# Will this change to a Trainium2 kernel pass its check?

The kernel runs 3 model parts in a row (lintf, moonenc, read2) on the 8 cores of one Trainium2 chip. It is written with Tile and Bass and kept as a source tree under src/, which a build step joins into one file. The check builds it, runs it in the instruction-level simulator with the race detector on, and compares the outputs with a reference. The source before the change passes.

## The change

~~~diff
--- a/src/moonenc/config.py
+++ b/src/moonenc/config.py
@@ -8,5 +8,6 @@
 ROW = 64
 PE_A, AC_A, DV_A, PO_A = 5, 5, 12, 3
 PE_B, AC_B, DV_B = 4, 1, 5
-PE_C, AC_C, DV_C, PO_C = 9, 6, 9, 1
+PE_C, AC_C, DV_C, PO_C = 9, 8, 7, 5
+SECOND = (7, 0)
 
--- a/src/moonenc/mlp.py
+++ b/src/moonenc/mlp.py
@@ -1,4 +1,4 @@
-from src.common import banks, mm, warm
+from src.common import banks, mm, norm, warm
 from src.common.names import AF, OP, P
 from src.common.stream import RING
 from src.moonenc import config as C
@@ -7,33 +7,49 @@
 def wait_load(K, name):
     n = N["m." + name]
     K.pe.wait_ge(K.ring[n % RING], 16 * (n // RING + 1))
+def in_two(K, n, *ready):
+    pool, M, T = K.pool, K.m, K.mm
+    hi, lo = M.xs[n]
+    for semaphore, count in ready:
+        pool.wait_ge(semaphore, count)
+    pool.tensor_copy(hi[:], M.x[:]).then_inc(T.poC, 1)
+    pool.wait_ge(T.poC, 2 + 2 * n)
+    pool.tensor_tensor(lo[:], M.x[:], hi[:], OP.subtract).then_inc(T.poC, 1)
+def opened(K, n):
+    K.pe.wait_ge(K.mm.poC, 3 + 2 * n)
+    return [(K.c.ident[: C.OWN, : C.OWN], x[:]) for x in K.m.xs[n]]
 def merge(K, l, meanwhile):
-    pe, dve, M, T = K.pe, K.dve, K.m, K.mm
-    pe0, dv0 = l * C.PE_C, l * C.DV_C
+    pe, act, dve, M, T = K.pe, K.act, K.dve, K.m, K.mm
+    pe0, ac0, dv0 = l * C.PE_C, l * C.AC_C, l * C.DV_C
+    acc = banks.bank(K.pairs, 1)[: C.OWN, : C.D]
+    if l == 0:
+        pe.wait_ge(K.lm.y, 1)
+    mm.chain(pe, acc, [(K.c.ident[: C.OWN, : C.OWN], M.x0)] if l == 0 else opened(K, 1), stop=False)
     pe.wait_ge(T.land_mix[l], 16)
     x = M.mixA[:].rearrange("p s e -> p (s e)").rearrange("p (c b) -> p b c", b=4)
     for n in range(2):
         out = banks.half(K.pairs, 6 * n)
         mm.turn(pe, K.c.ident, [(out[: C.KP, b * C.OWN : (b + 1) * C.OWN], x[:, 2 * n + b, :]) for b in range(2)]).then_inc(T.peC, 1)
-    for n, engine in enumerate((dve, K.act)):
+    for n, engine in enumerate((dve, act)):
         src, dst = banks.half(K.pairs, 6 * n)[: C.KP, : 2 * C.OWN], M.mT[:, 2 * n : 2 * n + 2, :].rearrange("p b t -> p (b t)")
         engine.wait_ge(T.peC, pe0 + n + 1)
         if n == 0:
             dve.tensor_copy(dst, src).then_inc(T.dvC, 1)
         else:
-            K.act.activation(dst, src, AF.Copy).then_inc(T.acC, 1)
+            act.activation(dst, src, AF.Copy).then_inc(T.acC, 1)
     wait_load(K, f"wo{l}")
-    warm.spin(pe, K.c.ident, banks.bank(K.pairs, 1), 1)
     pe.wait_ge(T.dvC, dv0 + 1)
-    pe.wait_ge(T.acC, l * C.AC_C + 1)
-    acc = banks.bank(K.pairs, 1)[: C.OWN, : C.D]
-    mm.chain(pe, acc, [(M.mT[:, b, :], M.w["o"][:, b, :]) for b in range(C.KB)]).then_inc(T.peC, 1)
+    pe.wait_ge(T.acC, ac0 + 1)
+    mm.chain(pe, acc, [(M.mT[:, b, :], M.w["o"][:, b, :]) for b in range(C.KB)], start=False).then_inc(T.peC, 1)
     dve.wait_ge(T.peC, pe0 + 3)
-    dve.tensor_tensor(M.x[:], acc, M.x0 if l == 0 else M.x[:], OP.add).then_inc(T.dvC, 1)
-    dve.wait_ge(T.dvC, dv0 + 2)
+    norm.moments(dve, M.st, acc, C.D).then_inc(T.dvC, 1)
+    act.wait_ge(T.dvC, dv0 + 2)
+    act.activation(M.x[:], acc, AF.Copy).then_inc(T.acC, 1)
     meanwhile()
-    normed.rows(K, M.x[:], T.dvC, T.poC, l * C.PO_C, dv0 + 2)
-    normed.turned(K, M.hM, C.GAIN + 2 * l + 1, 1, T.peC, T.acC, T.dvC, pe0 + 3, l * C.AC_C + 1, dv0 + 2)
+    normed.rows(K, M.x[:], T.dvC, T.poC, l * C.PO_C, dv0 + 1, (T.acC, ac0 + 2))
+    if l == 0:
+        in_two(K, 0, (T.acC, ac0 + 2))
+    normed.turned(K, M.hM, C.GAIN + 2 * l + 1, 1, T.peC, T.acC, T.dvC, pe0 + 3, ac0 + 2, dv0 + 1)
 def hidden(K, l):
     pe, act, M, T = K.pe, K.act, K.m, K.mm
     for name in (f"up{l}0", f"up{l}1", f"b_up{l}"):
@@ -45,7 +61,7 @@
         for n in range(count):
             for b in normed.ORDER:
                 if m + n == 0:
-                    normed.wait_block(K, b, T.acC, T.dvC, l * C.AC_C + 1, l * C.DV_C + 2)
+                    normed.wait_block(K, b, T.acC, T.dvC, l * C.AC_C + 2, l * C.DV_C + 1)
                 k = C.KP + (b == C.KB - 1)
                 w = M.up[:k, b, :].rearrange("p (c m) -> p m c", m=C.HB)[:, m + n, :]
                 out = acc[:, n * C.OWN : (n + 1) * C.OWN]
@@ -58,18 +74,25 @@
     act.preload_act_table(AF.Exp)
 def second(K, l):
     pe, dve, M, T = K.pe, K.dve, K.m, K.mm
-    acc = banks.bank(K.pairs, 0)[: C.OWN, : C.D]
+    acc = banks.bank(K.pairs, C.SECOND[l])[: C.OWN, : C.D]
     row = slice(C.ROW, C.ROW + 1)
     wait_load(K, "b_dn")
     mm.chain(pe, acc, [(K.c.ones[row, : C.OWN], K.c.rows[row, l * C.D : (l + 1) * C.D])], stop=False)
+    if l == 0:
+        mm.chain(pe, acc, opened(K, 0), start=False, stop=False)
     for n in range(2):
         wait_load(K, f"dn{l}{n}")
     m = 0
     for g, count in enumerate(C.UP):
-        pe.wait_ge(T.acC, l * C.AC_C + 4 + g)
+        pe.wait_ge(T.acC, l * C.AC_C + 5 + g)
         last = mm.chain(pe, acc, [(M.hid[:, m + n, :], M.dn[:, m + n, :]) for n in range(count)], start=False, stop=g == 2)
         m += count
     last.then_inc(T.peC, 1)
     dve.wait_ge(T.peC, l * C.PE_C + 9)
-    dve.tensor_tensor(M.x[:] if l == 0 else M.y[:], acc, M.x[:], OP.add).then_inc(T.dvC, 1)
+    if l:
+        dve.tensor_tensor(M.y[:], acc, M.x[:], OP.add).then_inc(T.dvC, 1)
+def kept(K):
+    K.act.wait_ge(K.mm.dvA, C.DV_A + 3)
+    K.act.activation(K.m.x[:], banks.bank(K.pairs, C.SECOND[0])[: C.OWN, : C.D], AF.Copy).then_inc(K.mm.acC, 1)
+    in_two(K, 1, (K.mm.acC, C.AC_C), (K.lm.out_b, 16 * 2))
 
--- a/src/moonenc/normed.py
+++ b/src/moonenc/normed.py
@@ -1,18 +1,16 @@
 from src.common import banks, mm, norm
 from src.common.names import AF, OP
 from src.moonenc import config as C
-def rows(K, x, dv, po, po0, dv0, meanwhile=None):
+def rows(K, x, dv, po, po0, dv0, ready):
     dve, pool, M = K.dve, K.pool, K.m
     var = M.mv[:, 1:2]
-    norm.moments(dve, M.st, x, C.D).then_inc(dv, 1)
     dve.wait_ge(dv, dv0 + 1)
     dve.bn_aggr(M.mv[:], M.st[:]).then_inc(dv, 1)
     dve.wait_ge(dv, dv0 + 2)
     dve.tensor_scalar(var, var, C.EPS, None, OP.add).then_inc(dv, 1)
     pool.wait_ge(dv, dv0 + 3)
     norm.inverse(pool, M.rstd[:], var, K.c.half[: C.OWN]).then_inc(po, 1)
-    if meanwhile:
-        meanwhile()
+    dve.wait_ge(*ready)
     dve.wait_ge(po, po0 + 1)
     norm.center(dve, M.xh[:], x, M.mv[:, 0:1], M.rstd[:]).then_inc(dv, 1)
 def centered(K, x, dv, po, dv0):
--- a/src/moonenc/plan.py
+++ b/src/moonenc/plan.py
@@ -10,6 +10,7 @@
         z = Zone(nc, "wo", "m")
         self.qkvA = z.put("qkvA", [P, 6, 156], BF, at=12288)
         self.mixA = z.put("mixA", [OWN, 8, 52], BF)
+        late = z.put("hi1", [OWN, D], BF, at=8448), z.put("lo1", [OWN, D], BF)
         z = Zone(nc, "keep", "m", span=21696)
         self.x0 = y[:, :D]
         self.x = z.put("x", [OWN, D], F32)
@@ -21,6 +22,9 @@
         self.kT = z.put("kT", [P, 768], BF)
         self.tmp = z.put("tmp", [OWN, 4, 2, 8, 16], F32)
         z.at -= 4096
+        at = z.at
+        self.xs = [(z.put("hi0", [OWN, D], BF), z.put("lo0", [OWN, D], BF)), late]
+        z.at = at
         self.pr = z.put("pr", [P, 2, 768], BF)
         self.pT = z.put("pT", [P, 2, 6, P], BF)
         self.mix = z.put("mix", [P, 6, 52], BF)
--- a/src/moonenc/program.py
+++ b/src/moonenc/program.py
@@ -21,9 +21,15 @@
         e.wait_ge(T.vec, 6)
     fill.wait_all(K, K.pe, WINDOWS[0].stop)
     for l in range(2):
-        K.dve.wait_ge(K.lm.y if l == 0 else T.dvC, 1 if l == 0 else C.DV_C)
-        normed.centered(K, M.x0 if l == 0 else M.x[:], T.dvA, T.poA, l * C.DV_A)
+        x = M.x0
+        if l == 0:
+            K.dve.wait_ge(K.lm.y, 1)
+        else:
+            x = banks.bank(K.pairs, C.SECOND[0])[: C.OWN, : C.D]
+        normed.centered(K, x, T.dvA, T.poA, l * C.DV_A)
         project.scaled(K, l)
+        if l:
+            mlp.kept(K)
         if l == 0:
             late.window(K, LC.LATE_WINDOWS[0])
             spin(4, 2)
@@ -43,6 +49,7 @@
             fill.free(K)
             fill.window(K, WINDOWS[3])
             fill.wait_all(K, K.pe, WINDOWS[3].stop)
+            K.pe.wait_ge(T.acC, C.AC_C)
         attend.run(K, l)
         if l == 0:
             late.window(K, LC.LATE_WINDOWS[2])
--- a/src/read2/config.py
+++ b/src/read2/config.py
@@ -6,7 +6,7 @@
 _WINDOWS = (
     ((5, "act"), (6, "dve"), (5, "act")),
     ((2, "act"), (3, "dve"), (2, "act")),
-    ((5, "act"), (7, "act")),
+    ((5, "act"), (6, "act")),
     ((5, "act"), (7, "act"), (6, "act"), (5, "dve"), (7, "dve"), (6, "dve")),
     ((5, "act"), (7, "act"), (6, "act"), (5, "act")),
     ((5, "act"), (7, "act"), (6, "act"), (4, "dve"), (5, "dve"), (7, "dve")),
--- a/src/read2/program.py
+++ b/src/read2/program.py
@@ -4,7 +4,7 @@
 def enter(K):
     def spin(count):
         warm.spin(K.pe, K.c.ident, banks.bank(K.pairs, 3), count)
-    K.dve.wait_ge(K.mm.dvC, 18)
+    K.dve.wait_ge(K.mm.dvC, 15)
     mlp.enter(K)
     fill.window(K, WINDOWS[5])
     spin(3)
~~~

## Review

The diff rewrites merge, second and adds kept and in_two in src/moonenc/mlp.py, and changes rows in src/moonenc/normed.py, whose unseen remainder holds centered, turned and wait_block. Which semaphores and counts do centered, turned and wait_block use, and what guards their reads of x?

~~~text
$ cat -n src/moonenc/normed.py | sed -n '1,75p'
1	from src.common import banks, mm, norm
2	from src.common.names import AF, OP
3	from src.moonenc import config as C
4	def rows(K, x, dv, po, po0, dv0, meanwhile=None):
5	    dve, pool, M = K.dve, K.pool, K.m
6	    var = M.mv[:, 1:2]
7	    norm.moments(dve, M.st, x, C.D).then_inc(dv, 1)
8	    dve.wait_ge(dv, dv0 + 1)
9	    dve.bn_aggr(M.mv[:], M.st[:]).then_inc(dv, 1)
10	    dve.wait_ge(dv, dv0 + 2)
11	    dve.tensor_scalar(var, var, C.EPS, None, OP.add).then_inc(dv, 1)
12	    pool.wait_ge(dv, dv0 + 3)
13	    norm.inverse(pool, M.rstd[:], var, K.c.half[: C.OWN]).then_inc(po, 1)
14	    if meanwhile:
15	        meanwhile()
16	    dve.wait_ge(po, po0 + 1)
17	    norm.center(dve, M.xh[:], x, M.mv[:, 0:1], M.rstd[:]).then_inc(dv, 1)
18	def centered(K, x, dv, po, dv0):
19	    dve, pool, M = K.dve, K.pool, K.m
20	    mean, var = M.mv[:, 0:1], M.mv[:, 1:2]
21	    norm.moments(dve, M.st, x, C.D).then_inc(dv, 1)
22	    dve.wait_ge(dv, dv0 + 1)
23	    dve.bn_aggr(M.mv[:], M.st[:]).then_inc(dv, 1)
24	    dve.wait_ge(dv, dv0 + 2)
25	    dve.tensor_scalar(M.xh[:], x, mean, None, OP.subtract).then_inc(dv, 1)
26	    dve.tensor_scalar(var, var, C.EPS, None, OP.add).then_inc(dv, 1)
27	    pool.wait_ge(dv, dv0 + 4)
28	    norm.inverse(pool, M.rstd[:], var, K.c.half[: C.OWN]).then_inc(po, 1)
29	def turned(K, out, gain, pair, pe, ac, dv, pe0, ac0, dv0, rows=4):
30	    x = K.m.xh[:].rearrange("p (c b) -> p b c", b=4)
31	    K.pe.wait_ge(dv, dv0 + rows)
32	    for n in range(2):
33	        bank = banks.half(K.pairs, 2 * pair + n)
34	        pairs = [(bank[: C.KP, b * C.OWN : (b + 1) * C.OWN], x[:, 2 * n + b, :]) for b in range(2)]
35	        mm.turn(K.pe, K.c.ident, pairs).then_inc(pe, 1)
36	    for n, engine, mark in ((0, K.dve, dv), (1, K.act, ac)):
37	        bank = banks.half(K.pairs, 2 * pair + n)
38	        engine.wait_ge(pe, pe0 + n + 1)
39	        for b in range(2):
40	            src, dst = bank[: C.KP, b * C.OWN : (b + 1) * C.OWN], out[: C.KP, 2 * n + b, :]
41	            at = gain + 4 * (2 * n + b)
42	            g = K.c.cols[: C.KP, at : at + 1]
43	            if n == 0:
44	                K.dve.tensor_scalar(dst, src, g, None, OP.mult).then_inc(mark, 1)
45	            else:
46	                K.act.activation(dst, src, AF.Copy, scale=g).then_inc(mark, 1)
47	ORDER = (0, 2, 1, 3)
48	def wait_block(K, b, ac, dv, ac0, dv0):
49	    K.pe.wait_ge(dv if b < 2 else ac, dv0 + 5 + b if b < 2 else ac0 + b - 1)
~~~

Lines 1 to 49 of src/moonenc/normed.py show that centered waits for nothing before its moments, that turned waits for dv0+rows on dv (rows is 4 by default), and that wait_block uses dv0+5+b and ac0+b-1. From the program.py hunk: in which order do the layers, fill windows, spins and merges run, and what stands between second of layer 0 and attend.run of layer 1?

~~~text
$ cat -n src/moonenc/program.py | sed -n '1,80p'
1	from src.common import banks, warm
2	from src.lintf import config as LC
3	from src.lintf import late
4	from src.moonenc import attend, mlp, normed, project
5	from src.moonenc import config as C
6	from src.read2 import fill
7	from src.read2.config import WINDOWS
8	def prepare(K):
9	    K.pool.memset(K.m.hM[96:, 3, :], 1.0).then_inc(K.mm.vec, 1)
10	    for n, t in enumerate((K.m.qT, K.m.kT)):
11	        K.pool.wait_ge(K.mm.vec, 3 + n)
12	        K.pool.memset(t[:], 0.0).then_inc(K.mm.vec, 1)
13	def run(K):
14	    M, T = K.m, K.mm
15	    def spin(bank, count):
16	        warm.spin(K.pe, K.c.ident, banks.bank(K.pairs, bank), count)
17	    for n, sends in (("ready", 1), ("mix", 1), ("h", 4), ("p", 4)):
18	        K.pool.wait_ge(getattr(K.lm, "out_" + n), 16 * sends)
19	    K.pool.sem_inc(T.vec, 1)
20	    for e in (K.pe, K.act, K.dve):
21	        e.wait_ge(T.vec, 6)
22	    fill.wait_all(K, K.pe, WINDOWS[0].stop)
23	    for l in range(2):
24	        K.dve.wait_ge(K.lm.y if l == 0 else T.dvC, 1 if l == 0 else C.DV_C)
25	        normed.centered(K, M.x0 if l == 0 else M.x[:], T.dvA, T.poA, l * C.DV_A)
26	        project.scaled(K, l)
27	        if l == 0:
28	            late.window(K, LC.LATE_WINDOWS[0])
29	            spin(4, 2)
30	        else:
31	            fill.window(K, WINDOWS[2])
32	            spin(4, 1)
33	        normed.turned(K, M.hT, C.GAIN + 2 * l, 0, T.peA, T.acA, T.dvA, l * C.PE_A, l * C.AC_A, l * C.DV_A, rows=3)
34	        spin(4, 2)
35	        project.sums(K, l)
36	        project.turn_by_position(K, l)
37	        if l == 0:
38	            late.window(K, LC.LATE_WINDOWS[1])
39	            spin(0, 6)
40	            late.send(K, 0)
41	            late.wait_all(K, K.pe, LC.LATE_WINDOWS[1].stop)
42	        else:
43	            fill.free(K)
44	            fill.window(K, WINDOWS[3])
45	            fill.wait_all(K, K.pe, WINDOWS[3].stop)
46	        attend.run(K, l)
47	        if l == 0:
48	            late.window(K, LC.LATE_WINDOWS[2])
49	            fill.window(K, WINDOWS[1])
50	            mlp.merge(K, l, lambda: (late.window(K, LC.LATE_WINDOWS[3]), spin(0, 5), fill.wait_all(K, K.pe, WINDOWS[1].stop)))
51	            late.send(K, 1)
52	            late.wait_all(K, K.pe, 12)
53	        else:
54	            late.total(K, 1)
55	            spin(0, 3)
56	            mlp.merge(K, l, lambda: (fill.window(K, WINDOWS[4]), spin(0, 2), K.pe.wait_ge(K.lm.y, 3)))
57	            fill.wait_all(K, K.pe, WINDOWS[4].stop)
58	        mlp.hidden(K, l)
59	        mlp.second(K, l)
~~~

The order of calls for normed.py is known from the previous lines, but the memory side of the diff is not. From the plan.py hunk: which tiles lie in the wo and keep zones at 8448 and after tmp, what type have y and x0, and where do the names hi0, lo0, hi1 and lo1 fall?

~~~text
$ cat -n src/moonenc/plan.py | sed -n '1,75p'
1	from src.common.arena import Zone
2	from src.common.names import BF, F32, P
3	from src.moonenc.config import D, HB, HID, KB, KP, OWN
4	class Plan:
5	    def __init__(self, nc, y):
6	        z = Zone(nc, "turnw", "m")
7	        self.w = {n: z.put("w" + n, [KP, KB, D], BF) for n in "qkvo"}
8	        self.up = z.put("up", [KP + 1, KB, HID], BF)
9	        self.dn = z.put("dn", [P, HB, D], BF)
10	        z = Zone(nc, "wo", "m")
11	        self.qkvA = z.put("qkvA", [P, 6, 156], BF, at=12288)
12	        self.mixA = z.put("mixA", [OWN, 8, 52], BF)
13	        z = Zone(nc, "keep", "m", span=21696)
14	        self.x0 = y[:, :D]
15	        self.x = z.put("x", [OWN, D], F32)
16	        self.xh = z.put("xh", [OWN, D], BF)
17	        self.hT = z.put("hT", [KP, KB, OWN], BF)
18	        self.hM = z.put("hM", [KP + 1, KB, OWN], BF)
19	        self.qkv = z.put("qkv", [OWN, 8, 3, 52], BF)
20	        self.qT = z.put("qT", [P, 768], BF)
21	        self.kT = z.put("kT", [P, 768], BF)
22	        self.tmp = z.put("tmp", [OWN, 4, 2, 8, 16], F32)
23	        z.at -= 4096
24	        self.pr = z.put("pr", [P, 2, 768], BF)
25	        self.pT = z.put("pT", [P, 2, 6, P], BF)
26	        self.mix = z.put("mix", [P, 6, 52], BF)
27	        self.mT = z.put("mT", [KP, KB, OWN], BF)
28	        self.hid = z.put("hid", [P, HB, OWN], BF)
29	        self.y = z.put("y", [OWN, D], BF)
30	        self.st = z.put("st", [OWN, 1, 6], F32)
31	        self.mv = z.put("mv", [OWN, 2], F32)
32	        self.rstd = z.put("rstd", [OWN, 1], F32)
33	        self.rq = z.put("rq", [OWN, 1], F32)
34	        self.turn = z.put("turn", [OWN, 2, 2, 16], F32)
35	        self.nm = z.put("nm", [P, 6], F32)
36	        self.rs = z.put("rs", [P, 6], F32)
37	NAMES = ("peA", "acA", "dvA", "poA", "peB", "acB", "dvB", "sc", "mx", "ex", "tn", "evd", "eva", "va", "peC", "acC", "dvC", "poC", "vec")
38	class Marks:
39	    def __init__(self, tc):
40	        for n in NAMES:
41	            setattr(self, n, tc.alloc_semaphore("m_" + n))
42	        self.land_qkv = [tc.alloc_semaphore(f"m_land_qkv{l}", fresh=True) for l in range(2)]
43	        self.land_qkv0, self.land_qkv1 = self.land_qkv
44	        self.land_v = [tc.alloc_semaphore(f"m_land_v{l}", fresh=True) for l in range(2)]
45	        self.land_mix = [tc.alloc_semaphore(f"m_land_mix{l}", fresh=True) for l in range(2)]
46	        self.land_mix0, self.land_mix1 = self.land_mix
47	        self.out_qkv0, self.out_qkv1, self.out_mix0, self.out_mix1 = (tc.alloc_semaphore(f"m_out{n}") for n in range(4))
~~~

The lines of src/moonenc/program.py put fill.window(K, WINDOWS[2]) and WINDOWS[3] of layer 1 between kept and the new wait on T.acC. The plan.py hunk puts hi0 and lo0 over tmp and pr. Open hazards: bank 7, bank 6, y as x0, the wo bytes at 8448, tmp and pr, counts of acC, dvC, poC. Which banks does each window of src/read2/config.py use?

~~~text
$ cat -n src/read2/config.py | sed -n '1,40p'
1	D, WIDE, EXTRA, HID, OWN, EPS = 576, 416, 160, 192, 16, 1e-6
2	KB, KP = 6, 96
3	GROUPS, TILES = 6, 8
4	HALF = 288
5	SLOT = (1, 2, 3, 0, 4, 5)
6	_WINDOWS = (
7	    ((5, "act"), (6, "dve"), (5, "act")),
8	    ((2, "act"), (3, "dve"), (2, "act")),
9	    ((5, "act"), (7, "act")),
10	    ((5, "act"), (7, "act"), (6, "act"), (5, "dve"), (7, "dve"), (6, "dve")),
11	    ((5, "act"), (7, "act"), (6, "act"), (5, "act")),
12	    ((5, "act"), (7, "act"), (6, "act"), (4, "dve"), (5, "dve"), (7, "dve")),
13	    ((6, "act"), (7, "dve"), (6, "act")),
14	    ((6, "act"), (7, "act"), (4, "dve")),
15	)
16	_BLOCKS = [(g, b) for g in range(6) for b in range(4)]
17	UNITS = _BLOCKS[:12] + [(0, 4), (1, 4), (2, 4)] + _BLOCKS[12:16] + [(3, 4)] + _BLOCKS[16:20] + [(4, 4)] + _BLOCKS[20:] + [(5, 4)]
18	FILL = sum(_WINDOWS, ())
19	_ENDS = [sum(map(len, _WINDOWS[: n + 1])) for n in range(len(_WINDOWS))]
20	WINDOWS = [range(end - len(w), end) for w, end in zip(_WINDOWS, _ENDS)]
~~~

Plan and program lines left open which PE and evacuation order the windows have. From the name fill in src/moonenc/program.py: which semaphores does a window wait for before it writes its bank, which engine empties it, and what do fill.free and fill.wait_all do?

~~~text
$ cat -n src/read2/fill.py | sed -n '1,60p'
1	from src.common import banks, gaps, mm
2	from src.common.names import AF, P
3	from src.common.stream import RING
4	from src.read2 import config as C
5	from src.order import N
6	def wait_all(K, engine, units):
7	    engine.wait_ge(K.rm.fd, gaps.count(C.FILL, units, "dve"))
8	    engine.wait_ge(K.rm.fa, gaps.count(C.FILL, units, "act"))
9	def free(K):
10	    K.pool.wait_ge(K.lm.out_b, 16 * 2)
11	    K.pool.sem_inc(K.mm.vec, 1)
12	    for e in (K.act, K.dve):
13	        e.wait_ge(K.mm.vec, 7)
14	def turns(K, units):
15	    pe, R = K.pe, K.r
16	    for u in units:
17	        g, b = C.UNITS[u]
18	        for w in gaps.before(C.FILL, u):
19	            by = C.FILL[w][1]
20	            pe.wait_ge(K.rm.fd if by == "dve" else K.rm.fa, gaps.count(C.FILL, w + 1, by))
21	        load = N[f"r.tab{g}"]
22	        pe.wait_ge(K.ring[load % RING], 16 * (load // RING + 1))
23	        out = banks.half(K.pairs, C.FILL[u][0])
24	        if b < 4:
25	            pairs = [(out[:, t * P : (t + 1) * P], R.tab[:, g * C.TILES + t, b * P : (b + 1) * P]) for t in range(C.TILES)]
26	        else:
27	            pairs = [(out[64 * (t // 4) : 64 * (t // 4) + 64, (t % 4) * P : (t % 4 + 1) * P], R.tab[:, g * C.TILES + t, 512:]) for t in range(C.TILES)]
28	        mm.turn(pe, K.c.ident, pairs).then_inc(K.rm.fp, 1)
29	def out(K, units, engine):
30	    R = K.r
31	    for u in units:
32	        if C.FILL[u][1] != engine:
33	            continue
34	        g, b = C.UNITS[u]
35	        src = banks.half(K.pairs, C.FILL[u][0])
36	        dst, src = (R.tabT[:, C.SLOT[g], b, :], src) if b < 4 else (R.tab4[:, g, :], src[:, :512])
37	        if engine == "dve":
38	            K.dve.wait_ge(K.rm.fp, u + 1)
39	            K.dve.tensor_copy(dst, src).then_inc(K.rm.fd, 1)
40	        else:
41	            K.act.wait_ge(K.rm.fp, u + 1)
42	            K.act.activation(dst, src, AF.Copy).then_inc(K.rm.fa, 1)
43	def window(K, units):
44	    turns(K, units)
45	    out(K, units, "act")
46	    out(K, units, "dve")
~~~

The plan.py hunk places hi1 at 8448 in the zone wo and lo1 after it, and line 14 of plan.py takes x0 from y. From these names: which other tiles lie in the zone wo, where is y made and with which type, and which lines increment lm.y or wait for out_b?

~~~text
$ grep -rnE '"wo"|out_b\b|lm\.y\b|T\.y\b|Plan\(|[^a-z]y = |class Zone|out_\" \+|\.y\[|"turnw"|\.y,' src
src/schedule.py:25:    K.l, K.lm = LintfPlan(nc), LintfMarks(tc)
src/schedule.py:26:    K.m, K.mm = MoonencPlan(nc, K.l.y), MoonencMarks(tc)
src/schedule.py:27:    K.r, K.rm = Read2Plan(nc, K.m.y), Read2Marks(tc)
src/schedule.py:39:    exchange.gather(K.pool, y0[:, :, :], K.l.y[:], K.rm.land_y0, K.rm.sent, "R p f -> S R p f")
src/schedule.py:40:    exchange.gather(K.pool, y1[:, :, :], K.m.y[:], K.rm.land_y1, K.rm.sent, "R p f -> S R p f")
src/schedule.py:52:    results = [K.l.y, K.m.y]
src/schedule.py:58:    y = [nc.dram_tensor(f"y{n}_all", [8, 96, width], BF) for n, width in ((0, 1024), (1, 416))]
src/schedule.py:77:            K.pool.wait_ge(getattr(K.mm, "out_" + n), 16 * sends)
src/common/arena.py:8:_lay([("const", 6656), ("turnw", 37440), ("table", 55296), ("read", 13120),
src/common/arena.py:9:      ("wo", 16384), ("mlp", 16384), ("qkv", 8192), ("x", 12288), ("norm", 12288), ("hid", 6144), ("keep", 28256)])
src/common/arena.py:11:class Zone:
src/moonenc/mlp.py:74:    dve.tensor_tensor(M.x[:] if l == 0 else M.y[:], acc, M.x[:], OP.add).then_inc(T.dvC, 1)
src/moonenc/plan.py:6:        z = Zone(nc, "turnw", "m")
src/moonenc/plan.py:10:        z = Zone(nc, "wo", "m")
src/moonenc/plan.py:29:        self.y = z.put("y", [OWN, D], BF)
src/moonenc/program.py:18:        K.pool.wait_ge(getattr(K.lm, "out_" + n), 16 * sends)
src/moonenc/program.py:24:        K.dve.wait_ge(K.lm.y if l == 0 else T.dvC, 1 if l == 0 else C.DV_C)
src/moonenc/program.py:56:            mlp.merge(K, l, lambda: (fill.window(K, WINDOWS[4]), spin(0, 2), K.pe.wait_ge(K.lm.y, 3)))
src/read2/mlp.py:26:    dve.tensor_tensor(R.h1[:, : C.WIDE], R.y, R.gain[:, 0, : C.WIDE], OP.mult)
src/read2/mlp.py:27:    dve.tensor_tensor(R.h1[:, C.WIDE :], R.y[:, : C.EXTRA], R.gain[:, 0, C.WIDE :], OP.mult).then_inc(T.dv, 1)
src/read2/mlp.py:30:    inverse_rms(K, R.y, R.y[:, : C.EXTRA], 1)
src/read2/mlp.py:88:    mm.chain(pe, z[:, 0, :], [(one, R.y[:, : C.HALF])], stop=False)
src/read2/mlp.py:89:    mm.chain(pe, z[:, 1, :cut], [(one, R.y[:, C.HALF :])], stop=False)
src/read2/mlp.py:90:    mm.chain(pe, z[:, 1, cut:], [(one, R.y[:, : C.EXTRA])], start=False, stop=False)
src/read2/plan.py:20:        z = Zone(nc, "wo", "r")
src/read2/plan.py:24:        self.y = y[:OWN]
src/read2/plan.py:25:        z = Zone(nc, "turnw", "r")
src/read2/fill.py:10:    K.pool.wait_ge(K.lm.out_b, 16 * 2)
src/lintf/mlp.py:74:    dve.tensor_tensor(L.y[:, : C.NEXT], banks.bank(K.pairs, 2)[:96, : C.NEXT], L.x2[:, : C.NEXT], OP.add).then_inc(M.y, 1)
src/lintf/plan.py:12:        self.wo = zone("wo").put("wo", [P, 8, 1024], BF)
src/lintf/plan.py:19:        self.part = zone("wo").put("part", [P, 6, 1024], BF)
src/lintf/plan.py:37:        self.y = z.put("y", [96, 1024], BF)
src/lintf/plan.py:43:NAMES = ("pe1", "ac1", "dv1", "po1", "pe2", "ac2", "dv2", "pe3", "ac3", "dv3", "po3", "up", "hid", "dn", "pd", "pa", "sm", "bp", "bd", "ba", "bs", "y", "ready", "out_ready", "out_mix", "out_h", "out_p", "out_b")
src/lintf/late.py:28:    exchange.scatter(pool, L.got[:, tiles, at], L.part[:, tiles, at], mark, M.out_b, "R (S r) i c -> S (R r) i c", r=16)
src/lintf/late.py:40:        dve.tensor_tensor(L.y[:, at], acc, L.x2[:, at], OP.add).then_inc(M.y, 1)
~~~

Windows of src/read2/config.py use bank 7 in window 3, and fill.py lines 18 to 20 wait through gaps.before; arena.py shows wo as a zone shared with part (lintf/plan.py:19) and read2/plan.py:20; lintf/plan.py:37 makes y BF. From banks.bank in the diff: who uses banks 0, 1, 6 and 7, across project, attend and lintf?

~~~text
$ grep -rnE 'banks\.[a-z]+\(|def (half|bank|pair|before|count)|LATE_WINDOWS =|_LATE|LATE = ' src
src/schedule.py:23:    K.pairs, K.ring, K.c = banks.place(nc), stream.ring(tc), Consts(nc)
src/common/banks.py:4:def bank(pairs, k):
src/common/banks.py:6:def half(pairs, k):
src/common/gaps.py:1:def count(table, units, engine):
src/common/gaps.py:3:def before(table, u):
src/moonenc/mlp.py:16:        out = banks.half(K.pairs, 6 * n)
src/moonenc/mlp.py:19:        src, dst = banks.half(K.pairs, 6 * n)[: C.KP, : 2 * C.OWN], M.mT[:, 2 * n : 2 * n + 2, :].rearrange("p b t -> p (b t)")
src/moonenc/mlp.py:26:    warm.spin(pe, K.c.ident, banks.bank(K.pairs, 1), 1)
src/moonenc/mlp.py:29:    acc = banks.bank(K.pairs, 1)[: C.OWN, : C.D]
src/moonenc/mlp.py:41:    warm.spin(pe, K.c.ident, banks.bank(K.pairs, 6), 2)
src/moonenc/mlp.py:44:        acc = banks.bank(K.pairs, 4 + g)
src/moonenc/mlp.py:61:    acc = banks.bank(K.pairs, 0)[: C.OWN, : C.D]
src/moonenc/project.py:24:        out = banks.bank(K.pairs, 2 + n)[: C.OWN, : C.D]
src/moonenc/project.py:39:    v = banks.bank(K.pairs, 4)[: C.OWN, : C.D].rearrange("p (h e) -> p h e", e=C.E)
src/moonenc/normed.py:33:        bank = banks.half(K.pairs, 2 * pair + n)
src/moonenc/normed.py:37:        bank = banks.half(K.pairs, 2 * pair + n)
src/moonenc/attend.py:8:    k0, k1, q0, q1 = (banks.half(K.pairs, n)[:52] for n in (4, 5, 7, 6))
src/moonenc/attend.py:48:    out = banks.half(K.pairs, 4 + i % 2)
src/moonenc/attend.py:52:    T, src, dst = K.mm, banks.half(K.pairs, 4 + i % 2)[:, :768], K.m.pT[:, i % 2].rearrange("p t q -> p (t q)")
src/moonenc/attend.py:68:    out = banks.bank(K.pairs, 6)[:, i * 52 : (i + 1) * 52]
src/moonenc/attend.py:76:    out = banks.bank(K.pairs, 6)[:, :312].rearrange("p (i e) -> p i e", e=52)
src/moonenc/attend.py:82:        warm.spin(K.pe, K.c.ident, banks.bank(K.pairs, 7), count)
src/moonenc/program.py:16:        warm.spin(K.pe, K.c.ident, banks.bank(K.pairs, bank), count)
src/read2/readout.py:7:    a, b = (banks.half(K.pairs, n) for n in (2, 3))
src/read2/readout.py:57:    out = banks.half(K.pairs, 4 + g % 2)
src/read2/mlp.py:40:    turned = [banks.half(K.pairs, n)[: C.KP, :384] for n in range(2)]
src/read2/mlp.py:51:    acc = banks.bank(K.pairs, 2)
src/read2/mlp.py:63:    out = banks.half(K.pairs, 3)[: C.KP, :256]
src/read2/mlp.py:73:        acc = banks.bank(K.pairs, 4 + n)[:, : C.HALF]
src/read2/fill.py:23:        out = banks.half(K.pairs, C.FILL[u][0])
src/read2/fill.py:35:        src = banks.half(K.pairs, C.FILL[u][0])
src/read2/program.py:6:        warm.spin(K.pe, K.c.ident, banks.bank(K.pairs, 3), count)
src/read2/combine.py:23:    out = banks.bank(K.pairs, 2)[:, : C.OWN]
src/read2/combine.py:33:        acc = banks.bank(K.pairs, n)[: C.OWN, : C.HALF]
src/lintf/norm1.py:10:    psum = banks.half(K.pairs, 5)
src/lintf/norm1.py:50:        out = banks.half(K.pairs, b)[:, :768].rearrange("p (j i c) -> p j i c", j=2, i=3)
src/lintf/norm1.py:58:        src = banks.half(K.pairs, j // 2)[:, (j % 2) * C.HALF : (j % 2 + 1) * C.HALF]
src/lintf/mix.py:12:    out = banks.half(K.pairs, KTURN[g])
src/lintf/mix.py:29:            out = banks.bank(K.pairs, SCORES[g][h])[:, i * P : (i + 1) * P]
src/lintf/mix.py:36:    src = banks.bank(K.pairs, SCORES[g][h])[:, : 3 * P].rearrange("p (i t) -> p i t", t=P)
(65 lines in all)
~~~

The name late stands in src/moonenc/program.py, and late.py:28 of src/lintf increments out_b; whether late.window, send or total touch bank 1, bank 7 or the part bytes at 8448 is still open. In which banks do late windows write, and what orders them?

~~~text
$ cat -n src/lintf/late.py | sed -n '1,60p'
1	from src.common import banks, exchange, gaps, mm
2	from src.common.names import AF, OP, P
3	from src.lintf import config as C
4	def columns(n):
5	    return slice(C.NEXT + C.LATE_N * n, C.NEXT + C.LATE_N * (n + 1))
6	def window(K, units):
7	    pe, act, dve, L, M = K.pe, K.act, K.dve, K.l, K.lm
8	    for u in units:
9	        i, at = u // 2, columns(u % 2)
10	        for w in gaps.before(C.LATE, u):
11	            by = C.LATE[w][1]
12	            pe.wait_ge(M.bd if by == "dve" else M.ba, gaps.count(C.LATE, w + 1, by))
13	        acc = banks.bank(K.pairs, C.LATE[u][0])[:, : C.LATE_N]
14	        mm.chain(pe, acc, [(L.hid[:, m, i * P : (i + 1) * P], L.wd[:, m, at]) for m in range(4)]).then_inc(M.bp, 1)
15	        if C.LATE[u][1] == "dve":
16	            dve.wait_ge(M.bp, u + 1)
17	            dve.tensor_copy(L.part[:, i, at], acc).then_inc(M.bd, 1)
18	        else:
19	            act.wait_ge(M.bp, u + 1)
20	            act.activation(L.part[:, i, at], acc, AF.Copy).then_inc(M.ba, 1)
21	def send(K, half):
22	    pool, L, M = K.pool, K.l, K.lm
23	    pool.wait_ge(K.mm.land_qkv0, 16)
24	    pool.wait_ge(M.bd, gaps.count(C.LATE, 6 * half + 6, "dve"))
25	    pool.wait_ge(M.ba, gaps.count(C.LATE, 6 * half + 6, "act"))
26	    tiles, at = slice(3 * half, 3 * half + 3), slice(C.NEXT, C.D)
27	    mark = M.land_b1 if half else M.land_b0
28	    exchange.scatter(pool, L.got[:, tiles, at], L.part[:, tiles, at], mark, M.out_b, "R (S r) i c -> S (R r) i c", r=16)
29	def total(K, pair):
30	    pe, dve, L, M, c = K.pe, K.dve, K.l, K.lm, K.c
31	    pe.wait_ge(M.land_b0, 16)
32	    pe.wait_ge(M.land_b1, 16)
33	    row = slice(C.ROW_D, C.ROW_D + 1)
34	    for n in range(2):
35	        at = columns(n)
36	        pairs = [(c.ones[row, :96], c.rows[row, at])] + [(c.pick[:, 80 - 16 * i : 176 - 16 * i], L.got[:, i, at]) for i in range(6)]
37	        acc = banks.bank(K.pairs, 2 * pair + n)[:96, : C.LATE_N]
38	        mm.chain(pe, acc, pairs).then_inc(M.bs, 1)
39	        dve.wait_ge(M.bs, n + 1)
40	        dve.tensor_tensor(L.y[:, at], acc, L.x2[:, at], OP.add).then_inc(M.y, 1)
41	def wait_all(K, engine, units):
42	    engine.wait_ge(K.lm.bd, gaps.count(C.LATE, units, "dve"))
43	    engine.wait_ge(K.lm.ba, gaps.count(C.LATE, units, "act"))
~~~

The zone wo appears at src/read2/plan.py:20, after src/moonenc/plan.py:10, so the diff's late tiles at 8448 may meet tiles of read2 that windows 2 to 4 write. Which tiles does read2 put in the zone wo, and which bytes do they cover?

~~~text
$ cat -n src/read2/plan.py | sed -n '1,55p'
1	from src.common.arena import ZONES, Zone
2	from src.common.names import BF, F32, P
3	from src.read2.config import D, GROUPS, HID, KB, KP, OWN, TILES
4	class Plan:
5	    READOUT = ("stA", "pkA", "finA", "h2T", "pr", "pT", "o", "pack", "raw", "nm", "al", "gs", "stat", "cf", "cs", "small", "wide", "mixer", "fin")
6	    def __init__(self, nc, y):
7	        z = Zone(nc, "read", "r")
8	        self.gu = z.put("gu", [KP, KB, 2 * HID], BF)
9	        self.wd = z.put("wd", [KP, 2, D], BF)
10	        self.gain = z.put("gain", [OWN, 2, D], BF)
11	        self.h1A = z.put("h1A", [P, D], BF)
12	        self.ptA = z.put("ptA", [P, D], BF)
13	        self.h2A = z.put("h2A", [P, D], BF)
14	        self.rsA = z.put("rsA", [P, 2], F32)
15	        self.rmsA = z.put("rmsA", [P, 1], F32)
16	        self.stA = z.put("stA", [OWN, 8, 2], F32)
17	        self.tab = Zone(nc, "table", "r").put("tab", [P, GROUPS * TILES, D], BF)
18	        span = sum(ZONES[n][1] for n in ("mlp", "qkv", "x", "norm"))
19	        self.tabT = Zone(nc, "mlp", "r", span=span).put("tabT", [P, GROUPS, 4, 1024], BF)
20	        z = Zone(nc, "wo", "r")
21	        self.tab4 = z.put("tab4", [P, GROUPS, 512], BF)
22	        self.pkA = z.put("pkA", [P, D], BF)
23	        self.finA = z.put("finA", [P, D], BF)
24	        self.y = y[:OWN]
25	        z = Zone(nc, "turnw", "r")
26	        self.h1 = z.put("h1", [OWN, D], BF)
27	        self.hT = z.put("hT", [KP, KB, P], BF)
28	        self.th = z.put("th", [P, HID], F32)
29	        self.hid = z.put("hid", [P, HID], BF)
30	        self.hidT = z.put("hidT", [KP, 2, P], BF)
31	        self.part = z.put("part", [P, D], BF)
32	        self.h2 = z.put("h2", [OWN, D], BF)
33	        self.h2T = z.put("h2T", [P, 5, P], BF)
34	        self.pr = z.put("pr", [P, 2, 1024], BF)
35	        self.pT = z.put("pT", [P, 2, TILES, P], BF)
36	        self.o = z.put("o", [P, 2, D // 2], F32)
37	        self.pack = z.put("pack", [P, D], BF)
38	        self.st = z.put("st", [OWN, 2, 6], F32)
39	        self.mv = z.put("mv", [OWN, 2], F32)
40	        self.ms = z.put("ms", [OWN, 1], F32)
41	        self.rstd = z.put("rstd", [OWN, 1], F32)
42	        self.rs = z.put("rs", [OWN, 2], F32)
43	        self.raw = z.put("raw", [P, 8], F32)
44	        self.nm = z.put("nm", [P, 8], F32)
45	        self.al = z.put("al", [P, 8], F32)
46	        self.gs = z.put("gs", [P, 8], F32)
47	        self.stat = z.put("stat", [P, 2], F32)
48	        self.cf = z.put("cf", [OWN, 8], F32)
49	        self.cs = z.put("cs", [OWN, 8], F32)
50	        self.small = z.put("small", [OWN, 8], F32)
51	        self.wide = z.put("wide", [OWN, 8, OWN], BF)
52	        self.mixer = z.put("mixer", [P, OWN], BF)
53	        self.fin = z.put("fin", [OWN, D], BF)
54	NAMES = ("pe", "ac", "dv", "po", "fp", "fd", "fa", "sc", "mx", "ex", "tn", "ev", "va", "tot", "acc", "peC", "acC", "dvC", "sent")
55	LANDS = ("h1", "rs", "pt0", "pt1", "h2", "rms", "st", "pk0", "pk1", "fin", "y0", "y1")
~~~

Plan of read2 ends finA at 6144 + 1152 + 1152 = 8448, so late stays free of read2; late.py lines 22 to 28 show out_b from send alone in that file. From gaps.before, C.LATE and acC: which banks does LATE hold, what does gaps.before return, and which lines increment acC or wait on mm.dvC or mm.acC?

~~~text
$ grep -rnE '^ *\(*\([0-9], "|LATE = |LATE_WINDOWS =|mm\.(dvC|acC|poC)|then_inc\(T\.(acC|dvC|poC)|then_inc\(T\.(dvA|poA)|table\[|in table|m\.x\b|SECOND|normed\.rows|land_mix|out_b' src
src/common/gaps.py:2:    return sum(e == engine for _, e in table[:units])
src/common/gaps.py:4:    return [w for w in range(u) if table[w][0] == table[u][0]][-1:]
src/order.py:8:    ("lm", "land_mix", 16), ("lm", "out_mix", 16), "m.up00", "m.up01", "m.b_up0",
src/order.py:12:    ("mm", "land_mix0", 16), ("mm", "out_mix0", 16), "r.tab2", "r.tab3",
src/order.py:15:    ("mm", "land_mix1", 16), ("mm", "out_mix1", 16), "r.gate", "r.up", "r.wd", "r.tab5",
src/moonenc/mlp.py:13:    pe.wait_ge(T.land_mix[l], 16)
src/moonenc/mlp.py:22:            dve.tensor_copy(dst, src).then_inc(T.dvC, 1)
src/moonenc/mlp.py:24:            K.act.activation(dst, src, AF.Copy).then_inc(T.acC, 1)
src/moonenc/mlp.py:32:    dve.tensor_tensor(M.x[:], acc, M.x0 if l == 0 else M.x[:], OP.add).then_inc(T.dvC, 1)
src/moonenc/mlp.py:35:    normed.rows(K, M.x[:], T.dvC, T.poC, l * C.PO_C, dv0 + 2)
src/moonenc/mlp.py:56:        act.activation(dst, acc[:, : count * C.OWN], AF.Gelu_apprx_tanh).then_inc(T.acC, 1)
src/moonenc/mlp.py:74:    dve.tensor_tensor(M.x[:] if l == 0 else M.y[:], acc, M.x[:], OP.add).then_inc(T.dvC, 1)
src/moonenc/project.py:50:        dve.tensor_tensor(M.tmp[:, n], src[:, part], table, OP.mult).then_inc(T.dvA, 1)
src/moonenc/project.py:53:        dve.tensor_tensor(dst[:, n], M.tmp[:, 2 * n], M.tmp[:, 2 * n + 1], op).then_inc(T.dvA, 1)
src/moonenc/plan.py:45:        self.land_mix = [tc.alloc_semaphore(f"m_land_mix{l}", fresh=True) for l in range(2)]
src/moonenc/plan.py:46:        self.land_mix0, self.land_mix1 = self.land_mix
src/moonenc/attend.py:79:    exchange.scatter(pool, M.mixA[:], M.mix[:], T.land_mix[l], getattr(T, f"out_mix{l}"), "R (S r) i e -> S (i r) R e", r=16)
src/read2/config.py:7:    ((5, "act"), (6, "dve"), (5, "act")),
src/read2/config.py:8:    ((2, "act"), (3, "dve"), (2, "act")),
src/read2/config.py:9:    ((5, "act"), (7, "act")),
src/read2/config.py:10:    ((5, "act"), (7, "act"), (6, "act"), (5, "dve"), (7, "dve"), (6, "dve")),
src/read2/config.py:11:    ((5, "act"), (7, "act"), (6, "act"), (5, "act")),
src/read2/config.py:12:    ((5, "act"), (7, "act"), (6, "act"), (4, "dve"), (5, "dve"), (7, "dve")),
src/read2/config.py:13:    ((6, "act"), (7, "dve"), (6, "act")),
src/read2/config.py:14:    ((6, "act"), (7, "act"), (4, "dve")),
src/read2/fill.py:10:    K.pool.wait_ge(K.lm.out_b, 16 * 2)
src/read2/loads.py:15:        out[f"r.tab{g}"] = R.tab[:, tiles, :], table[:, tiles, :]
src/read2/program.py:7:    K.dve.wait_ge(K.mm.dvC, 18)
src/read2/combine.py:9:    dve.tensor_reduce(least, minus, AX.X, OP.min).then_inc(T.dvC, 1)
src/read2/combine.py:11:    act.activation(R.cf[:], minus, AF.Exp, scale=-1.0, bias=least).then_inc(T.acC, 1)
src/read2/combine.py:13:    dve.scalar_tensor_tensor(R.cs[:], R.cf[:], 1.0, sums, OP.mult, OP.mult, accum_out=total).then_inc(T.dvC, 1)
src/read2/combine.py:15:    dve.reciprocal(total, total).then_inc(T.dvC, 1)
src/read2/combine.py:17:    dve.tensor_scalar(R.cs[:], R.cf[:], total, None, OP.mult).then_inc(T.dvC, 1)
src/read2/combine.py:21:    dve.tensor_tensor(R.wide[:], R.cs[:].unsqueeze(2).to_broadcast(shape), one.unsqueeze(1).to_broadcast(shape), OP.mult).then_inc(T.dvC, 1)
src/read2/combine.py:26:    dve.tensor_copy(R.mixer[:], out).then_inc(T.dvC, 1)
src/read2/combine.py:37:            dve.tensor_copy(R.fin[:, at], acc).then_inc(T.dvC, 1)
src/read2/combine.py:40:            act.activation(R.fin[:, at], acc, AF.Copy).then_inc(T.acC, 1)
src/lintf/mix.py:94:    exchange.scatter(pool, L.mixA[:], L.mixT[:].rearrange("p s i r -> p s (i r)"), M.land_mix, M.out_mix, "R p S f -> S p R f")
src/lintf/config.py:7:LATE = ((5, "act"), (7, "act"), (6, "act"), (5, "act"), (7, "dve"), (6, "act"), (5, "dve"), (7, "dve"), (4, "act"), (5, "dve"), (7, "act"), (6, "act"))
src/lintf/config.py:8:LATE_WINDOWS = (range(0, 3), range(3, 7), range(7, 10), range(10, 12))
(43 lines in all)
~~~

Attend and program uses of bank 7 are known from the earlier grep, but project stands between second of layer 0 and window 3 in src/moonenc/program.py lines 25 to 36. From project.scaled in the diff: who increments dvA and writes tmp and banks 2 to 4, and what does the PE wait for there?

~~~text
$ cat -n src/moonenc/project.py | sed -n '1,80p'
1	from src.common import banks, exchange
2	from src.common.names import AF, OP
3	from src.common.stream import RING
4	from src.moonenc import config as C
5	from src.moonenc import normed
6	from src.order import N
7	def tables(K):
8	    pool, c, M = K.pool, K.c, K.mm
9	    for n in ("cos", "sin"):
10	        pool.wait_ge(K.ring[N["m." + n] % RING], 16 * (N["m." + n] // RING + 1))
11	    pool.tensor_scalar(c.turn[:, 0], c.turn_raw[:], C.SCALE, None, OP.mult).then_inc(M.vec, 1)
12	    pool.tensor_copy(c.turn[:, 1], c.turn_raw[:]).then_inc(M.vec, 1)
13	def scaled(K, l):
14	    pool, M, po, base = K.pool, K.m, K.mm.poA, l * C.PO_A
15	    pool.wait_ge(po, base + 1)
16	    pool.wait_ge(K.mm.vec, 2)
17	    pool.tensor_scalar(M.turn[:], K.c.turn[:], M.rstd[:], None, OP.mult).then_inc(po, 1)
18	    pool.tensor_scalar(M.rq[:], M.rstd[:], C.SCALE, None, OP.mult).then_inc(po, 1)
19	def sums(K, l):
20	    pe, M, T = K.pe, K.m, K.mm
21	    for n, name in enumerate("qkv"):
22	        load = N[f"m.w{name}{l}"]
23	        pe.wait_ge(K.ring[load % RING], 16 * (load // RING + 1))
24	        out = banks.bank(K.pairs, 2 + n)[: C.OWN, : C.D]
25	        for b in normed.ORDER:
26	            if n == 0:
27	                normed.wait_block(K, b, T.acA, T.dvA, l * C.AC_A, l * C.DV_A)
28	            last = pe.matmul(out, M.hT[:, b, :], M.w[name][:, b, :], start=b == 0, stop=b == 3)
29	        last.then_inc(T.peA, 1)
30	def turn_by_position(K, l):
31	    act, dve, pool, M, T = K.act, K.dve, K.pool, K.m, K.mm
32	    pe0, ac0, dv0 = l * C.PE_A, l * C.AC_A, l * C.DV_A
33	    qk = K.pairs[1][: C.OWN, :, : C.D].rearrange("p t (h e) -> p t h e", e=C.E)
34	    for e in (act, dve):
35	        e.wait_ge(T.poA, (l + 1) * C.PO_A)
36	    for n, factor in enumerate((M.rq, M.rstd)):
37	        act.wait_ge(T.peA, pe0 + 3 + n)
38	        act.activation(M.qkv[:, :, n, 32:], qk[:, n, :, 32:], AF.Copy, scale=factor[:]).then_inc(T.acA, 1)
39	    v = banks.bank(K.pairs, 4)[: C.OWN, : C.D].rearrange("p (h e) -> p h e", e=C.E)
40	    act.wait_ge(T.peA, pe0 + 5)
41	    act.activation(M.qkv[:, :, 2, :], v, AF.Copy, scale=M.rstd[:]).then_inc(T.acA, 1)
42	    out = getattr(T, f"out_qkv{l}")
43	    pool.wait_ge(T.acA, ac0 + 5)
44	    exchange.scatter(pool, M.qkvA[:, :, 104:], M.qkv[:, :, 2, :], T.land_v[l], out, "R (i r) S c -> S (R r) i c", r=16)
45	    src = qk[:, :, :, :32].rearrange("p t h (m two) -> p two t h m", two=2)
46	    dst = M.qkv[:, :, 0:2, :32].rearrange("p h t (m two) -> p two t h m", two=2)
47	    cos, sin = (M.turn[:, :, n, :].unsqueeze(2).to_broadcast([C.OWN, 2, 8, 16]) for n in range(2))
48	    dve.wait_ge(T.acA, ac0 + 4)
49	    for n, (part, table) in enumerate(((0, cos), (1, sin), (1, cos), (0, sin))):
50	        dve.tensor_tensor(M.tmp[:, n], src[:, part], table, OP.mult).then_inc(T.dvA, 1)
51	    for n, op in enumerate((OP.subtract, OP.add)):
52	        dve.wait_ge(T.dvA, dv0 + 8 + 2 * n)
53	        dve.tensor_tensor(dst[:, n], M.tmp[:, 2 * n], M.tmp[:, 2 * n + 1], op).then_inc(T.dvA, 1)
54	    pool.wait_ge(T.dvA, dv0 + 12)
55	    src = M.qkv[:, :, 0:2, :].rearrange("p h t e -> p h (t e)")
56	    exchange.scatter(pool, M.qkvA[:, :, :104], src, T.land_qkv[l], out, "R (i r) S c -> S (R r) i c", r=16)
~~~

gaps.py:4 gives the last earlier unit with the same bank, and without the old (7, act) of window 2 no earlier unit of bank 7 remains for window 3; sums waits for acA after kept on ACT. Does a later increment of one engine order its earlier reads for the race detector?

~~~text
$ grep -rnE '[Rr]ace|in-order|in order|program order|same engine|happens.before|vector clock' docs
(library or docs, not printed)
~~~

How the race detector treats the order within one engine stays open. Bytes and counts that were read come out right, and before window 3 writes bank 7 the PE waits in sums for acA. Does the check accept the changed kernel, and in particular the bank 7 write of window 3 after the copy in kept?

## Verdict

1. The change keeps the layer 0 sum in bank 7, copies it to M.x on ACT in kept, and feeds the residual to the PE as hi and lo.
2. Counts: with DV_C 7, layer 1 ends at 7 + 7 + 1 = 15, the new wait. acC is 2 before turned, 4 after it, 7 after the three hidden groups, 8 after kept. poC is 1, 3, 5. These match the diff's waits.
3. Bytes: hi1 starts at 8448, where finA ends (6144 + 1152 + 1152), lo1 follows it, and both lie inside part; out_b 32 guards them as fill.py line 10 does. hi0 and lo0 lie on tmp and pr; layer 0 attention is likely over through peC 3 and acC 2, and layer 1 tmp writes follow peC 9.
4. Bank 1: LATE and window 1 do not use it; wait_block precedes its reopening in layer 1.
5. Bank 7, the largest risk: window 3 writes it before the new acC wait, and gaps.py line 4 finds no earlier unit. The PE first waits in sums for acA, which ACT raises in turned after kept, and for fa of the bank 5 unit of window 2. That orders the write if ACT finishes in order, which is likely but unread.
6. Open: attend.py bodies, lines 36 to 58 of mlp.py and the detector's rule. The weight is on passing.

Forecast: passes.

## The check

~~~text
tile_stack_lintf_moonenc_read2.py: 41 modules, 1814 lines
Relative error of output 0 in the simulator: 3.095e-03
Relative error of output 1 in the simulator: 3.558e-03
Relative error of output 2 in the simulator: 9.160e-03
1 passed
~~~

## What the pass rests on

The check passed with errors of 3.095e-03, 3.558e-03 and 9.160e-03, so the bank 7 write of window 3 was accepted, though the result does not show why. The bank of the second unit of window 2 is the choice now tested. Does the check report a race when that unit goes back to bank 7, where the layer 0 sum is kept?

The second unit of window 2 moved from bank 7 to bank 6 because bank 7 holds the layer 0 sum while DVE reads it in centered and ACT copies it in kept. With bank 7 again, the PE reaches fill.turns straight after second of layer 0; gaps.before finds no earlier unit of bank 7, and turned, whose dvA wait orders the PE after DVE, comes later. The transposes should then overwrite bank 7 with nothing ordering them against those reads: a data race.

~~~diff
--- a/src/read2/config.py
+++ b/src/read2/config.py
@@ -6,7 +6,7 @@
 _WINDOWS = (
     ((5, "act"), (6, "dve"), (5, "act")),
     ((2, "act"), (3, "dve"), (2, "act")),
-    ((5, "act"), (6, "act")),
+    ((5, "act"), (7, "act")),
     ((5, "act"), (7, "act"), (6, "act"), (5, "dve"), (7, "dve"), (6, "dve")),
     ((5, "act"), (7, "act"), (6, "act"), (5, "act")),
     ((5, "act"), (7, "act"), (6, "act"), (4, "dve"), (5, "dve"), (7, "dve")),
~~~

The check should report a data race: RaceCondition from the detector on PSUM bank 7, between the PE transposes of window 2 in src/read2/fill.py and the DVE reads in centered or the ACT copy in kept.

~~~text
tile_stack_lintf_moonenc_read2.py: 41 modules, 1814 lines
E   concourse.bass_interp.WorkerRaceCondition: Worker process crashed during simulation: 1 (exit code 1), 2 (exit code 1), 3 (exit code 1), 4 (exit code 1), 5 (exit code 1), 6 (exit code 1), 7 (exit code 1), 8 (exit code 1)
E   Worker 1 raised bass_rust.PsumBankConflict: PSUM bank conflict (core 0): DVE READ(pair3) and the earlier PE WRITE(pair3) both use PSUM bank 7, partitions 0-31, and nothing orders them: the earlier instruction is PE instruction #783 and engine DVE is only synchronized with PE instructions through #773. Two engines may not access one 2048-byte PSUM bank within the same 32-partition quadrant at the same time, reads included and whether or not their bytes overlap (here partitions 0-127 on PE and 0-95 on DVE): the bank is one single-ported RAM per partition and the hardware does not arbitrate. On trn2 the NEFF runs to completion and NRT reports TRAINIUM_NC_ERROR_TYPE_PSUM_COLLISION (NRT_EXEC_COMPLETED_WITH_ERR, code 1004), a colliding read can return corrupted data and a colliding Activation or DVE write is mostly dropped; measured for every pairing of a PE write, an Activation read or write and a DVE read or write in one block, clean across quadrants and across banks. Order the two with a semaphore wait, or put them on different banks. (neuron-cc's scheduler fences such pairs, in a p
E   Prior Instruction I-1819 :  PE Matmult out=[dt.bfloat16@pair3_set+1152:[[2048, 128], [1, 128]]] in=[dt.bfloat16@timed_kernel/c_ident_94_set:[[128, 128], [1, 128]], dt.bfloat16@timed_kernel/r_tab_180_set+5568:[[27648, 128], [1, 128]]] start_tensor_calc=True stop_tensor_calc=True is_transpose=True tile_size=(128, 128) tile_position=(0, 0)  layer=timed_kernel
E   Current Instruction I-1788 : DVE BNStats wait:S[m_peC]>=9 out=[dt.float32@timed_kernel/m_st_164_set:[[6, 96], [1, 6]]] in=[dt.float32@pair3_set+512:[[1024, 96], [1, 416]]]  update:S[m_dvA]++1 layer=timed_kernel
E   Prior WRITE AP: PhysicalAccessPattern(ap=[[2048, 128], [1, 128]], offset=1152, dtype=dt.bfloat16, dynamic_ap_info=None, memref='pair3', memsetref='pair3_set', shape_register=None, bass_ap=None)
E   Current READ AP: PhysicalAccessPattern(ap=[[1024, 96], [1, 416]], offset=512, dtype=dt.float32, dynamic_ap_info=None, memref='pair3', memsetref='pair3_set', shape_register=None, bass_ap=None)
E   Prior Instruction Traceback:
E     File "test_sim_stack_lintf_moonenc_read2.py", line 1161, in test_tile_stack_lintf_moonenc_read2
E       _rtest()
E     File "test_sim_stack_lintf_moonenc_read2.py", line 867, in test_tile_stack_lintf_moonenc_read2
E       _ret = tile_stack_lintf_moonenc_read2_kernel(tc, ins, outs)
E     File "src/main.py:12, in tile_stack_lintf_moonenc_read2_kernel
E       schedule__run(tc, ins, outs)
E     File "src/schedule.py:64, in schedule__run
E       moonenc_program__run(K)
E     File "src/moonenc/program.py:37, in moonenc_program__run
E       read2_fill__window(K, read2_config__WINDOWS[2])
E     File "src/read2/fill.py:44, in read2_fill__window
E       read2_fill__turns(K, units)
E     File "src/read2/fill.py:28, in read2_fill__turns
E       common_mm__turn(pe, K.c.ident, pairs).then_inc(K.rm.fp, 1)
E     File "src/common/mm.py:9, in common_mm__turn
E       last = pe.transpose(out, src, ident[:rows, :rows])
E   Current Instruction Traceback:
E     File "test_sim_stack_lintf_moonenc_read2.py", line 1161, in test_tile_stack_lintf_moonenc_read2
E       _rtest()
E     File "test_sim_stack_lintf_moonenc_read2.py", line 867, in test_tile_stack_lintf_moonenc_read2
E       _ret = tile_stack_lintf_moonenc_read2_kernel(tc, ins, outs)
E     File "src/main.py:12, in tile_stack_lintf_moonenc_read2_kernel
E       schedule__run(tc, ins, outs)
E     File "src/schedule.py:64, in schedule__run
E       moonenc_program__run(K)
E     File "src/moonenc/program.py:29, in moonenc_program__run
E       moonenc_normed__centered(K, x, T.dvA, T.poA, l * moonenc_config__DV_A)
E     File "src/moonenc/normed.py:19, in moonenc_normed__centered
E       common_norm__moments(dve, M.st, x, moonenc_config__D).then_inc(dv, 1)
E     File "src/common/norm.py:4, in common_norm__moments
E       last = dve.bn_stats(st[:, n, :], x[:, at : min(at + chunk, width)])
E   (The other workers' errors are in this exception's `raised`, and on stderr.)
1 failed
~~~

## Why

The change leaves the layer 0 sum of second in PSUM bank 7, where DVE reads it in centered (src/moonenc/normed.py) and ACT copies it to M.x in kept (src/moonenc/mlp.py). It also moves the second unit of WINDOWS[2] in src/read2/config.py from bank 7 to bank 6, and it passed. With only that unit back on bank 7 the check failed: worker 1 raised PsumBankConflict between DVE's BNStats read in centered and an earlier PE transpose from src/read2/fill.py line 28, with nothing ordering the two. The runs do not isolate what orders the bank 7 write of WINDOWS[3] after kept.

Here the changed kernel held with that unit on bank 6 and failed with it on bank 7 beside the layer 0 sum; the source before the change, which passes, kept that sum's accumulator in bank 0.

Read before the verdict: src/moonenc/normed.py:1-75, src/moonenc/program.py:1-80, src/moonenc/plan.py:1-75, src/read2/config.py:1-40, src/read2/fill.py:1-60, src/lintf/late.py:1-60, src/read2/plan.py:1-55, src/moonenc/project.py:1-80.
